# Will this change to a Trainium2 kernel pass its check?

The kernel runs 3 model parts in a row (dino, conformer, roberta) on the 8 cores of one Trainium2 chip. It is written with Tile and Bass and kept as a source tree under src/, which a build step joins into one file. The check builds it, runs it in the instruction-level simulator with the race detector on, and compares the outputs with a reference. The source before the change passes.

## The change

~~~diff
--- a/src/common/home.py
+++ b/src/common/home.py
@@ -18,19 +18,21 @@
                 if rank == 0:
                     for view, queue in zip(pair, (self.nc.sync, self.nc.scalar)):
                         self.apart.add(self.copy_out(view, queue))
-    def copy_out(self, view, queue=None):
-        return (queue or self.nc.sync).dma_start(out=view(self.out), in_=view(self.landed))
+    def copy_out(self, view, queue=None, src=None):
+        return (queue or self.nc.sync).dma_start(out=view(self.out), in_=view(self.landed) if src is None else src)
 class Backlog:
     def __init__(self, exchange):
         self.exchange, self.todo = exchange, []
-    def add(self, home, rows=128):
-        for lo in range(0, home.out.shape[0], rows):
-            self.todo.append((home, lambda t, lo=lo: t[lo : lo + rows, :]))
+    def add(self, home, rows=128, first=0):
+        for lo in range(first, home.out.shape[0], rows):
+            self.add_part(home, lambda t, lo=lo: t[lo : lo + rows, :])
+    def add_part(self, home, view, src=None):
+        self.todo.append(lambda: home.copy_out(view, src=src))
     def run(self, n=1, behind=None):
         now, self.todo = self.todo[:n], self.todo[n:]
         for _, rank in self.exchange.arms(ENG.SP):
             if rank == 0:
-                copies = [home.copy_out(view) for home, view in now]
+                copies = [copy() for copy in now]
                 if behind is not None:
                     follow(self.exchange.tc, copies[0], behind, "a quiet time of the queues begins here")
 
--- a/src/common/stream.py
+++ b/src/common/stream.py
@@ -1,7 +1,7 @@
 from src.common.names import BF16, P, bytes_of
 from src.common.order import follow
 RING = 8
-EASY, STEADY, BRISK = 2, 3, 5
+EASY, STEADY, BRISK = 2, 3, 7
 class Load:
     def __init__(self, name, shape, copies, tile=None):
         self.name, self.shape, self.copies, self.tile = name, list(shape), copies, tile
--- a/src/conformer/mlp_1.py
+++ b/src/conformer/mlp_1.py
@@ -94,5 +94,4 @@
         c.stream.upto(c.wp1.loads[3], depth=BRISK)
         beside()
         c.exchange.sent("p_sent", mlp.parts, block=True)
-    c.areas["x_in"].end()
 
--- a/src/dino/traffic.py
+++ b/src/dino/traffic.py
@@ -1,7 +1,7 @@
 from src.common.exchange import HALF, Transfer, crosses
 from src.common.home import HOME_SENT
 from src.common.names import CORES, DIE, P
-from src.dino.config import G, KH, KN, NC, NEXT_T, TG, output_tile
+from src.dino.config import G, KH, KN, NC, NEXT_D, NEXT_T, TG, output_tile
 from src.dino.plan import FPC, NFC, OUT_CHUNKS
 ATTENTION = (*(f"h{c}" for c in range(NC)), "gotA", "gotB")
 MLP = (
@@ -32,6 +32,12 @@
     to_pair(k, "x2", run(0), run(1))
 def first_run(rank, part):
     return 8 * (rank % 2 ^ part) + G * (rank // 2)
+def late_stores(k, next_x, backlog):
+    rows = DIE * P
+    for j, x in enumerate(next_x):
+        backlog.add_part(k.home, lambda t, j=j: t[j * P : (j + 1) * P, 0:NEXT_D], x[:])
+    backlog.add_part(k.home, lambda t: t[0:rows, NEXT_D:])
+    backlog.add(k.home, first=rows)
 def place(c, landed, rank):
     m0, n, part = OUT_CHUNKS[c]
     first, col = first_run(rank, part), output_tile(m0, rank % 2)
@@ -62,8 +68,16 @@
     acquire = [x[:, cols(side)] for x in next_x for side in range(2)]
     k.exchange.go_in_parts(Transfer(f"next{m0}", sends, acquire, engines=HALF, sent=HOME_SENT), part == 1)
 def send_home(k, behind):
-    chunks = range(len(OUT_CHUNKS))
-    copies = lambda landed, rank: [(0, place(c, landed, rank), k.rows[c][:]) for c in chunks]
-    k.exchange.go(k.home.transfer("rows", copies), behind=behind)
+    def copies(landed, rank):
+        for c, (m0, _, part) in enumerate(OUT_CHUNKS):
+            to, src = place(c, landed, rank), k.rows[c][:]
+            skip = DIE * P - TG * first_run(rank, part) if m0 < KN else 0
+            if skip <= 0:
+                yield 0, to, src
+            elif skip < G * TG:
+                g, skip = divmod(skip, TG)
+                assert g == G - 1
+                yield 0, to[skip:, g, :], src[skip:, g, :]
+    k.exchange.go(k.home.transfer("rows", lambda landed, rank: list(copies(landed, rank))), behind=behind)
     k.exchange.sent(HOME_SENT, [t[:] for t in k.rows], block=True)
 
--- a/src/schedule.py
+++ b/src/schedule.py
@@ -14,7 +14,7 @@
 from src.dino.ln2 import oproj_ln2_gate_up
 from src.dino.plan import Dino
 from src.dino.start import ln1_and_qk
-from src.dino.traffic import open_attention, open_mlp
+from src.dino.traffic import late_stores, open_attention, open_mlp
 from src.roberta.plan import Roberta
 from src.roberta.stages import layers
 from src.roberta.start import prepare
@@ -56,10 +56,11 @@
             self.stream.upto(self.conformer.f1down, behind=self.start.counted, depth=BRISK)
     def run_conformer(self):
         c = self.conformer
-        self.backlog.add(self.dino.home)
+        late_stores(self.dino, c.xs, self.backlog)
         open_early(c)
         mlp_1(c, self.start, lambda: self.backlog.run(3))
         attention(c, lambda: self.backlog.run(2))
+        c.areas["x_in"].end()
         self.roberta = Roberta(self.prog, self.ins[2], self.outs[2])
         open_late(c, self.roberta.x_in)
         convolution(c)
~~~

## Review

The diff moves the end of area x_in, adds late_stores and changes the order of output copies. From the schedule hunk: where do run_conformer and the stages around it call backlog.run and pass c.xs on?

~~~text
$ cat -n src/schedule.py | sed -n '24,100p'
24	        with tc.manual_schedule():
25	            schedule.run_dino()
26	            schedule.run_conformer()
27	            schedule.run_roberta()
28	class Schedule:
29	    def __init__(self, prog, ins, outs):
30	        self.prog, self.ins, self.outs = prog, ins, outs
31	        self.stream, self.backlog = prog.stream, prog.backlog
32	    def run_dino(self):
33	        k = self.dino = Dino(self.prog, self.ins[0], self.outs[0])
34	        k.place_attention()
35	        open_attention(k)
36	        ln1_and_qk(k)
37	        attend(k)
38	        k.place_mlp()
39	        self.conformer = Conformer(self.prog, self.ins[1], self.outs[1])
40	        open_mlp(k, self.conformer.xs)
41	        oproj_ln2_gate_up(k)
42	        rest_of_hidden(k)
43	        self.conformer.plan_loads()
44	        self.conformer.place()
45	        self.conformer.make_constants()
46	        self.stream.upto(self.conformer.f1up, depth=EASY)
47	        self.start = Start(self.conformer)
48	        mlp_down(k, self.conformer.xs, self.beside_down, self.start.turn)
49	    def beside_down(self, i):
50	        if i == 9:
51	            self.start.count_early(0, 1)
52	        if i == 10:
53	            self.start.count_early(2, 3)
54	            bank = self.dino.areas["down_ps"].tile([P, 1024], BF16, "vectors", tag="down")
55	            self.start.normalize(bank)
56	            self.stream.upto(self.conformer.f1down, behind=self.start.counted, depth=BRISK)
57	    def run_conformer(self):
58	        c = self.conformer
59	        self.backlog.add(self.dino.home)
60	        open_early(c)
61	        mlp_1(c, self.start, lambda: self.backlog.run(3))
62	        attention(c, lambda: self.backlog.run(2))
63	        self.roberta = Roberta(self.prog, self.ins[2], self.outs[2])
64	        open_late(c, self.roberta.x_in)
65	        convolution(c)
66	        mlp_2(c, self.roberta.x_in, self.beside_mlp_2)
67	        self.backlog.add(c.home)
68	    def beside_mlp_2(self, what):
69	        if what == "up":
70	            self.stream.upto(self.roberta.w[0, "w_v"], depth=BRISK)
71	            prepare(self.roberta)
72	        elif what == "rows":
73	            self.stream.upto(self.roberta.w[0, "w_up"], depth=STEADY)
74	    def run_roberta(self):
75	        layers(self.roberta, self.backlog.run)
~~~

run_conformer queues the copies at line 59, runs 3 and 2 of them inside mlp_1 and attention, and line 75 hands backlog.run to layers. Following those names: where do backlog, x_in, the xs tiles, and NEXT_D appear over src, so that the counts of copies and runs can be compared?

~~~text
$ grep -rnE 'backlog|x_in\b|\.xs\b|next_x\b|NEXT_D\b|NEXT_T\b' src
src/dino/down.py:19:def mlp_down(k, next_x, beside, ahead):
src/dino/down.py:37:                hand_over(k, c, next_x)
src/dino/traffic.py:4:from src.dino.config import G, KH, KN, NC, NEXT_T, TG, output_tile
src/dino/traffic.py:13:def open_mlp(k, next_x):
src/dino/traffic.py:14:    k.exchange.open([k.h2all[:], k.hid_got[:], k.x2h[:], k.home.landed, *(x[:] for x in next_x)], MLP)
src/dino/traffic.py:44:        for tile in range(NEXT_T // P):
src/dino/traffic.py:49:def hand_over(k, c, next_x):
src/dino/traffic.py:59:                to, src = next_x[core ^ tile], k.rows[c][at : at + size, g, :]
src/dino/traffic.py:62:    acquire = [x[:, cols(side)] for x in next_x for side in range(2)]
src/dino/config.py:22:NEXT_T, NEXT_D = 1024, 1024
src/dino/config.py:23:KN = NEXT_D // P // 2
src/dino/start.py:22:    k.areas["x_in"].end()
src/dino/start.py:127:        k.areas["x_in"].end(*(f"xt0_{i}" for i in range(3)), *(f"xt{c}" for c in range(1, NC)), "ln1_row")
src/dino/plan.py:10:    Area("x_in", 23),
src/dino/plan.py:38:        x_in, ins, keep = self.areas["x_in"], self.ins, self.areas["keep"]
src/dino/plan.py:41:        self.xt0 = [x_in.tile([P, D // 3], BF16, f"xt0_{i}") for i in range(3)]
src/dino/plan.py:42:        self.xt = [x_in.tile([P, D], BF16, f"xt{c}") for c in range(1, NC)]
src/dino/plan.py:48:        self.ln1_row = x_in.tile([2, D], BF16, "ln1_row")
src/dino/plan.py:51:        self.bias_row, bias_row = lone_row("bias_row", x_in, [row("b_q"), row("b_k"), row("b_v")], HD)
src/schedule.py:31:        self.stream, self.backlog = prog.stream, prog.backlog
src/schedule.py:40:        open_mlp(k, self.conformer.xs)
src/schedule.py:48:        mlp_down(k, self.conformer.xs, self.beside_down, self.start.turn)
src/schedule.py:59:        self.backlog.add(self.dino.home)
src/schedule.py:61:        mlp_1(c, self.start, lambda: self.backlog.run(3))
src/schedule.py:62:        attention(c, lambda: self.backlog.run(2))
src/schedule.py:64:        open_late(c, self.roberta.x_in)
src/schedule.py:66:        mlp_2(c, self.roberta.x_in, self.beside_mlp_2)
src/schedule.py:67:        self.backlog.add(c.home)
src/schedule.py:75:        layers(self.roberta, self.backlog.run)
src/common/program.py:13:        self.backlog = Backlog(self.exchange)
src/roberta/stages.py:28:        k.areas["x_in"].end()
src/roberta/start.py:19:        k.transpose(ps[:, j, :], k.x_in[:, X, feat(1, 2 * g + j)])
src/roberta/start.py:32:    x = k.x_in[:, swapped(k, X), :].rearrange("p o d -> p (o d)")
src/roberta/plan.py:8:    Area("x_in", 4),
src/roberta/plan.py:27:        self.x_in = self.areas["x_in"].tile([P, 2, D], BF16, "x_in")
src/conformer/traffic.py:20:def open_late(c, next_x):
src/conformer/traffic.py:22:    c.exchange.open([*recv, next_x[:, 1, :], c.home.landed], LATE)
src/conformer/traffic.py:50:def hand_over(c, next_x, i):
src/conformer/traffic.py:52:    own, peers = (next_x[:, j, lo : lo + n] for j in range(2))
src/conformer/mlp_1.py:14:        shares = self.c.xs[j][:].rearrange("p (side share n) -> p share side n", side=2, share=2)
(53 lines in all)
~~~

The grep gave backlog calls at schedule.py 59, 61, 62, 67 and 75, and an end of an x_in area at src/roberta/stages.py 28. Next, from line 75 of schedule.py: how many copies do the runs in layers take, and when, relative to the copies queued?

~~~text
$ cat -n src/roberta/stages.py | sed -n '1,66p'
1	from src.common.arena import BankQueue
2	from src.common.home import HOME_SENT
3	from src.common.names import ALU
4	from src.roberta.config import NL
5	from src.roberta.steps import Steps
6	from src.roberta.traffic import open_block
7	FIRST = """
8	    TA0 cA0@a kA0 TA1 cA1@a qA0 kA1 TA2 cA2@a qA1 kA2 TA3 cA3@a columns qA2 kA3 qA3 KeA0@a KeA1@a QeA0 QeA1
9	    VA0 VA1 TB0 cB0 TB1 cB1@a TB2 cB2 TB3 cB3@a VA2 VA3 VeA@a kB0 kB1 kB2 kB3 KeB0@a KeB1@a qB0 qB1 qB2 qB3
10	    QeB1 QeB0 VB0 VB1 SA1 MA1 SA0 MA0 VB2 VB3 mTA1 mcA1@a VeB@a STA1 PA1 SB0 mTA0 mcA0 STA0 PA0 MB0
11	    PVA1 DA1 mTB0 mcB0 PVA0 xTA1 xcA1@a DA0 STB0 xTA0 xcA0@a PB0 rsA SB1 RA1 OA10 OA11 uA1@a RA0 OA0 OA1 uA0@a
12	    MB1 mTB1 mcB1 PVB0 DB0 STB1 PB1 xTB0 xcB0@a rsB RB1 PVB1 DB1 aA1
13	    norm_columns xTB1 xcB1@a OB10 OB11 gelu uB1@a RB0 OB0 OB1 uB0@a aA0 w16@v gA nA0 z2@A1 z2@A0 tA0 nA1 tA1 eA4@a tA2 eA0 eA6
14	    eA1 eA7 eA2 eA3 upA eA5@a yA0 yA1 yA2 geA4 geA5 geA6 geA0 geA1 geA7 yA3 geA12 geA8 geA9 geA2 geA3 geA13
15	    geA10 geA14 geA15 geA11
16	"""
17	ATTENTION = """
18	    fuB1 VA0 QA2 QA0 KA2 VA1 KA0 VA2 QA1 KA1 QA3 QeA0@a faB0 faB1 {after_B} fgB@p fnB0 ftB0 fnB1 VA3 ftB1 feB4@a
19	    KA3 ftB2 frB@p feB5@a KeA1@a feB0 feB1 VB0 feB2 feB3 feB6 feB7 KB2 KB3 VeA KB0 KB1 QeA1 KeB1 VB1 SA1 KeA0@a
20	    KeB0@a MA1 SA0 MA0 VB2 RA0 QB0 QB1 QeB0@a VB3 VeB@a mTA1 mTA0 mcA0 mcA1@a SB0 MB0 STA0 PA0 STA1 PA1 QB2 mTB0
21	    mcB0 PVA0 DA0 QB3 QeB1@a PVA1 DA1 xTA0 xcA0@a STB0 PB0 SB1 xTA1 xcA1 OA0 RA1 OA1 uA0@a OA10 OA11 uA1@a MB1
22	    mTB1 mcB1 PVB0 DB0 STB1 PB1 RB1 xTB0 xcB0@a z1 PVB1 DB1 aA0 {after_A} z1 xTB1 xcB1@a RB0 aA1 gA@p nA0 nA1
23	    OB10 OB11 gelu uB1@a OB0 OB1 {warm} tA0 tA1 tA2 eA0 uB0 eA1 eA6 eA2 eA7 eA4@a eA5@a eA3 upA yA0 geA0 geA1 geA2 geA3
24	    yA1 geA4 yA2 geA8 geA9 geA5 geA10 yA3 geA11 geA6 geA7 geA12 geA13 geA14 geA15
25	"""
26	def ffn(k, steps, layer, store):
27	    if layer == 0:
28	        k.areas["x_in"].end()
29	        k.areas["raw"].end()
30	        scratch = k.consts.scratch[:, 0:1]
31	        k.nc.gpsimd.tensor_tensor(out=scratch, in0=scratch, in1=scratch, op=ALU.add)
32	    steps("w10 rA aB0 aB1 gB nB0 nB1" if layer == 0 else "w14 rA aB0 aB1 gB@p nB0 nB1")
33	    steps("DNA0 DNA1 tB0 eB0 eB1 eB2 eB3 tB1 tB2 eB4 eB5 eB6 eB7 DNA2")
34	    steps.ffn.up(1, range(0, 2))
35	    steps("DNA3 fuA0 fuA1 rB")
36	    steps.ffn.up(1, range(2, 4))
37	    steps("w6")
38	    if layer == 0:
39	        store(4)
40	    steps.ffn.up_pipeline(1, range(4, 9))
41	    steps("faA0 faA1 fgA@p fnA0 fnA1 frA@p")
42	    steps.ffn.up(1, range(9, 10))
43	    steps.ffn.up_pipeline(1, range(10, 15))
44	    steps.ffn.up(1, range(15, 16))
45	    steps("exp dnB0 dnB1 dnB2 dnB3 fuB0 ftA0 feA0 feA1 feA2 feA3 ftA1 ftA2 feA4@a feA5@a feA6@a feA7@a")
46	    steps("dnB10 dnB11 dnB12 dnB13")
47	def last_ffn(k, steps, store):
48	    steps("rA aB0 aB1 gB@p nB0 nB1")
49	    steps("dnA0 dnA1 dnA2 dnA3 fuA0 tB0 eB0 eB1 eB2 eB3 tB1 tB2 eB4 eB5 eB6 eB7")
50	    steps("dnA10 dnA11 dnA12 dnA13 fuA1 rB faA0 faA1 fgA@p")
51	    store(8, k.last_pe)
52	    steps.norm(1, 0).finish_half()
53	    steps.ffn.up(1, range(0, 1))
54	    steps.ffn.up_pipeline(1, range(1, 15))
55	    steps.ffn.up(1, range(15, 16))
56	    steps("exp_ln dnB0 dnB1 dnB2 dnB3 fuB0 dnB20 dnB21 dnB22 dnB23 fuB2 faB0 dnB30 dnB31 dnB32 dnB33 fuB3 faB2 faB3")
57	    steps("fgB@x")
58	    steps.norm(1, 1).finish_half()
59	def layers(k, store):
60	    k.banks = BankQueue(k.arena.psum)
61	    open_block(k)
62	    k.spread_rows()
63	    steps = None
64	    for layer in range(NL):
65	        steps = Steps(k, layer, steps)
66	        if layer == 0:
~~~

The dino/traffic.py lines 44 to 62 that the grep showed decide which core and tile the next rows reach. Next, from the late_stores hunk: what does each next_x tile on core 0 hold, and what do place() and send_home address?

~~~text
$ cat -n src/dino/traffic.py | sed -n '1,70p'
1	from src.common.exchange import HALF, Transfer, crosses
2	from src.common.home import HOME_SENT
3	from src.common.names import CORES, DIE, P
4	from src.dino.config import G, KH, KN, NC, NEXT_T, TG, output_tile
5	from src.dino.plan import FPC, NFC, OUT_CHUNKS
6	ATTENTION = (*(f"h{c}" for c in range(NC)), "gotA", "gotB")
7	MLP = (
8	    "ln2_0", "ln2_1", *(f"hid{c}" for c in range(NFC)), "x2", "rows", HOME_SENT,
9	    *sorted({f"next{m0}" for m0, _, _ in OUT_CHUNKS if m0 < KN}),
10	)
11	def open_attention(k):
12	    k.exchange.open([k.h[:], k.gotA[:], k.gotB[:]], ATTENTION)
13	def open_mlp(k, next_x):
14	    k.exchange.open([k.h2all[:], k.hid_got[:], k.x2h[:], k.home.landed, *(x[:] for x in next_x)], MLP)
15	def to_pair(k, sem, *copies):
16	    k.exchange.go(Transfer.across(sem, 1, *copies))
17	def exchange_heads(k):
18	    pattern = "R p (S t) -> S p R t"
19	    k.exchange.all_to_all("gotA", k.gotA[:], k.mixA[:], pattern)
20	    k.exchange.all_to_all("gotB", k.gotB[0 : P // 2], k.mixB[:], pattern)
21	    return k.nc.vector.tensor_copy(k.gotB[P // 2 : P, 0::2, :], k.gotB[0 : P // 2, 1::2, :])
22	def send_hidden(k, c):
23	    f = slice(c * FPC, (c + 1) * FPC)
24	    to_pair(k, f"hid{c}", *((k.hid_got[:, 1 - side, f, :], k.hid[:, side, f, :]) for side in range(2)))
25	def output_runs(side):
26	    return (0, KN, KN * side), (KN, KH - KN, 2 * KN + (KH - KN) * side)
27	def send_residual(k):
28	    def run(i):
29	        m, n, _ = output_runs(0)[i]
30	        first = lambda rank: output_runs(1 - rank % 2)[i][2]
31	        return k.x2h[:, 1, m : m + n], lambda rank: k.x2[:, first(rank) : first(rank) + n, :]
32	    to_pair(k, "x2", run(0), run(1))
33	def first_run(rank, part):
34	    return 8 * (rank % 2 ^ part) + G * (rank // 2)
35	def place(c, landed, rank):
36	    m0, n, part = OUT_CHUNKS[c]
37	    first, col = first_run(rank, part), output_tile(m0, rank % 2)
38	    runs = landed.rearrange("(s p) n -> p s n", p=TG)
39	    return runs[:, first : first + G, col * P : (col + n) * P]
40	def pieces(rank, part):
41	    found = []
42	    for g in range(G):
43	        first = TG * (first_run(rank, part) + g)
44	        for tile in range(NEXT_T // P):
45	            lo, hi = max(first, P * tile), min(first + TG, P * (tile + 1))
46	            if lo < hi:
47	                found.append((tile, lo - P * tile, g, lo - first, hi - lo))
48	    return found
49	def hand_over(k, c, next_x):
50	    m0, n, part = OUT_CHUNKS[c]
51	    if m0 >= KN:
52	        return
53	    cols = lambda side: slice(output_tile(m0, side) * P, (output_tile(m0, side) + n) * P)
54	    def sends(rank):
55	        copies = []
56	        for tile, row, g, at, size in sorted(pieces(rank, part), key=lambda piece: -piece[-1]):
57	            first = tile // DIE * DIE
58	            for core in range(first, first + DIE):
59	                to, src = next_x[core ^ tile], k.rows[c][at : at + size, g, :]
60	                copies.append((core, to[row : row + size, cols(rank % 2)], src))
61	        return sorted(copies, key=lambda copy: not crosses(rank, copy[0]))
62	    acquire = [x[:, cols(side)] for x in next_x for side in range(2)]
63	    k.exchange.go_in_parts(Transfer(f"next{m0}", sends, acquire, engines=HALF, sent=HOME_SENT), part == 1)
64	def send_home(k, behind):
65	    chunks = range(len(OUT_CHUNKS))
66	    copies = lambda landed, rank: [(0, place(c, landed, rank), k.rows[c][:]) for c in chunks]
67	    k.exchange.go(k.home.transfer("rows", copies), behind=behind)
68	    k.exchange.sent(HOME_SENT, [t[:] for t in k.rows], block=True)
~~~

stages.py printed store(4) at line 39 and store(8, k.last_pe) at line 51; traffic.py showed next_x indexed by core ^ tile, and the diff builds skip on TG, G and DIE. Next, from those names: what are their values, and what does output_tile give?

~~~text
$ cat -n src/dino/config.py | sed -n '1,50p'
1	from src.common.names import CORES, EVERY_CORE, P
2	T = 1152
3	NT = T // P
4	D = 1536
5	KT = D // P
6	H = 3
7	E = 64
8	HD = H * E
9	F = 4096
10	TH = T // 2
11	TL = T // CORES
12	G = 2
13	TG = TL // G
14	FH = F // 2
15	FT = FH // P
16	KH = KT // 2
17	EPS = 1e-6
18	CHUNKS = ((0, P), (P, P), (2 * P, P), (3 * P, P), (4 * P, E))
19	NC = len(CHUNKS)
20	COL_Q01, COL_QK2, COL_K01, COL_V = 0, P, 2 * P, 3 * P
21	BIAS_Q01, BIAS_K01, BIAS_QK2, BIAS_V01, BIAS_V2 = range(5)
22	NEXT_T, NEXT_D = 1024, 1024
23	KN = NEXT_D // P // 2
24	def chunk_at(c, peer):
25	    first, n = CHUNKS[c]
26	    if peer:
27	        first = TH if c == NC - 1 else TH + E + first
28	    return slice(first, first + n)
29	def output_tile(m, side):
30	    return KN * side + m if m < KN else 2 * KN + (KH - KN) * side + m - KN
31	def input_shard_spec() -> dict[str, tuple]:
32	    by_head = (None, EVERY_CORE)
33	    return {
34	        "x": ("hbm", None),
35	        "w_q": by_head,
36	        "w_k": by_head,
37	        "w_v": by_head,
38	        "b_q": (EVERY_CORE,),
39	        "b_k": (EVERY_CORE,),
40	        "b_v": (EVERY_CORE,),
41	        "w_gate": (None, "hbm"),
42	        "w_up": (None, "hbm"),
43	        "b_gate": ("hbm",),
44	        "b_up": ("hbm",),
45	    }
~~~

The store calls in ffn are at line 39, within layer 0, and in last_ffn at line 51; the loop in layers continues beyond line 66. Next, from that loop: where else is store called, and do the runs cover every queued copy?

~~~text
$ cat -n src/roberta/stages.py | sed -n '59,118p'
59	def layers(k, store):
60	    k.banks = BankQueue(k.arena.psum)
61	    open_block(k)
62	    k.spread_rows()
63	    steps = None
64	    for layer in range(NL):
65	        steps = Steps(k, layer, steps)
66	        if layer == 0:
67	            steps(FIRST)
68	        else:
69	            k.banks.order()
70	            after_B, after_A, warm = ("w16@v", "w16@v", "z2@A0 z2@A1") if layer == 1 else ("w16@v", "w12@v", "z3")
71	            steps(ATTENTION.format(after_A=after_A, after_B=after_B, warm=warm))
72	        if layer < NL - 1:
73	            ffn(k, steps, layer, store)
74	        else:
75	            last_ffn(k, steps, store)
76	    k.exchange.sent(HOME_SENT, [t[:] for t in k.fin.values()], block=True)
~~~

The mlp_1.py hunk removes the x_in end, and the grep line 14 there shows c.xs being read. Next, from that hunk: who reads the xs tiles, and at what lines do beside() and the stream loads stand?

~~~text
$ cat -n src/conformer/mlp_1.py | sed -n '1,80p'
1	from src.common.names import ACTF, ALU, BF16, P
2	from src.common.norm import SQRT
3	from src.common.stream import BRISK
4	from src.common.turns import of_tile, run_of
5	from src.conformer.config import FIRST_TURN, SLOTS, D, NT, TAPS
6	from src.conformer.mlp import Mlp
7	from src.conformer.norm import keep_warm, moments, turn_of
8	def turn_slot(c, j, m):
9	    return turn_of(c, f"x{j}", m, "g_f1", "b_f1", lambda k: c.h[j][:, k, :])
10	class Start:
11	    def __init__(self, c):
12	        self.c, self.moments = c, {}
13	    def _count(self, j, share):
14	        shares = self.c.xs[j][:].rearrange("p (side share n) -> p share side n", side=2, share=2)
15	        return self.moments[j].count(shares[:, share])
16	    def count_early(self, *slots):
17	        for j in slots:
18	            self.moments[j] = moments(self.c, at_once=SLOTS)
19	            self._count(j, 0)
20	    def count(self, j):
21	        last = self._count(j, 1)
22	        self.moments[j].aggregate()
23	        return last
24	    def normalize(self, bank):
25	        c = self.c
26	        c.prog.preload(ACTF.Sqrt)
27	        c.vec.make(0, bank, c.consts.ident, c.areas["parameters"])
28	        self.counted = self.count(0)
29	        self.moments[0].invert(SQRT)
30	        self.own = turn_slot(c, 0, self.moments[0])
31	        self.own.normalize(run_of(0, FIRST_TURN[0][0]), c.xs[0][:, run_of(0, FIRST_TURN[0][0])])
32	    def turn(self):
33	        keep_warm(self.c, 2, (self.counted,))
34	        tiles = range(FIRST_TURN[0][0])
35	        self.own.turn(tiles)
36	        for k in tiles:
37	            self.own.read(k, FIRST_TURN[0][1])
38	        return self.counted
39	def mlp_1(c, start, beside):
40	    nc = c.nc
41	    with c.areas["mlp"] as c.ph:
42	        mlp = c.mlp = Mlp(c, "f1", c.f1up, c.f1down, "b_f1up")
43	        turns, count = {}, start.count
44	        def normed(j):
45	            start.moments[j].invert(SQRT)
46	            turns[j] = turn_slot(c, j, start.moments[j])
47	            return turns[j].normalize(slice(0, D), c.xs[j][:])
48	        def turned(j, act=True):
49	            for k in (0, 4):
50	                turns[j].turn(range(k, k + 4))
51	            for k in range(NT):
52	                turns[j].read(k, act and k >= 4)
53	        own, partner = mlp.up_begin(0), mlp.up_begin(1)
54	        c.diag = c.areas["taps"].tile([P, TAPS * NT, P], BF16, "diag")
55	        def first(k):
56	            if k < 4:
57	                own.by_k(k)
58	            if k == 1:
59	                count(1)
60	            if k == 3:
61	                normed(1)
62	                c.stream.upto(c.wo_loads[-1], depth=BRISK)
63	        start.own.in_step(of_tile(c.xs[0]), FIRST_TURN, first, begun=True)
64	        turned(1)
65	        for sums, k in ((own, 4), (own, 5), (partner, 0), (partner, 1), (partner, 2)):
66	            sums.by_k(k)
67	        count(2)
68	        normed(2)
69	        for sums, k in ((own, 6), (partner, 3), (own, 7), (partner, 4)):
70	            sums.by_k(k)
71	        count(3)
72	        turned(2)
73	        partner.by_k(5, 6, 7)
74	        normed(3)
75	        c.turn_block(2)
76	        c.prog.preload(ACTF.Silu)
77	        mlp.silu(0, own)
78	        mlp.silu(1, partner)
79	        c.double_rotary()
80	        mlp.up_slot(2, lambda: turned(3, act=False))
~~~

config.py gives T 1152 and D 1536 and imports P; with DIE*P rows taken first, late_stores queues tiles, one column part and row blocks, against runs of 3, 2, 4 and 8 seen so far. From the home.py hunk: what shape has out, and does anything drain leftover copies?

~~~text
$ cat -n src/common/home.py | sed -n '1,45p'
1	from src.common.exchange import Transfer
2	from src.common.names import BF16, ENG
3	from src.common.order import Apart, follow
4	HOME_SENT = "home_sent"
5	class Home:
6	    def __init__(self, exchange, layer, out):
7	        self.exchange, self.nc = exchange, exchange.nc
8	        self.out = out[:, :]
9	        self.landed = exchange.nc.dram_tensor(f"{layer}_landed", list(out.shape), BF16)[:, :]
10	        self.apart = Apart(exchange.tc, "no two stores write the same part of the output")
11	    def transfer(self, sem, copies, part=lambda landed: landed):
12	        sends = lambda rank: copies(self.landed, rank)
13	        return Transfer(sem, sends, acquire=[part(self.landed)], sent=HOME_SENT)
14	    def store(self, *views):
15	        for i in range(0, len(views), 2):
16	            pair = views[i : i + 2]
17	            for _, rank in self.exchange.arms(*(ENG.SP, ENG.Activation)[: len(pair)]):
18	                if rank == 0:
19	                    for view, queue in zip(pair, (self.nc.sync, self.nc.scalar)):
20	                        self.apart.add(self.copy_out(view, queue))
21	    def copy_out(self, view, queue=None):
22	        return (queue or self.nc.sync).dma_start(out=view(self.out), in_=view(self.landed))
23	class Backlog:
24	    def __init__(self, exchange):
25	        self.exchange, self.todo = exchange, []
26	    def add(self, home, rows=128):
27	        for lo in range(0, home.out.shape[0], rows):
28	            self.todo.append((home, lambda t, lo=lo: t[lo : lo + rows, :]))
29	    def run(self, n=1, behind=None):
30	        now, self.todo = self.todo[:n], self.todo[n:]
31	        for _, rank in self.exchange.arms(ENG.SP):
32	            if rank == 0:
33	                copies = [home.copy_out(view) for home, view in now]
34	                if behind is not None:
35	                    follow(self.exchange.tc, copies[0], behind, "a quiet time of the queues begins here")
~~~

mlp_1.py lines 41 to 80 show c.xs being read by count and normed but end before the beside call of the hunk. Following the names DIE, SLOTS, T and Home: how large are the outputs?

~~~text
$ grep -rnE 'beside\(\)|^(DIE|SLOTS|NL|T|D|P|CORES|NT)\b.*=|^[A-Z_, ]*\b(DIE|SLOTS)\b.* = |Home\(|Apart\(|\bxs =|\.todo|store\(|HOME_SENT|\.copy_out|xs\[|\.landed\b' src
src/dino/sidejobs.py:27:        def store():
src/dino/sidejobs.py:36:        self.run(lambda: k.vec.turn(bank, k.consts.ident), lambda: k.vec.store(k.areas["keep"]))
src/dino/sidejobs.py:43:            def store():
src/dino/sidejobs.py:63:        def store():
src/dino/traffic.py:2:from src.common.home import HOME_SENT
src/dino/traffic.py:8:    "ln2_0", "ln2_1", *(f"hid{c}" for c in range(NFC)), "x2", "rows", HOME_SENT,
src/dino/traffic.py:14:    k.exchange.open([k.h2all[:], k.hid_got[:], k.x2h[:], k.home.landed, *(x[:] for x in next_x)], MLP)
src/dino/traffic.py:63:    k.exchange.go_in_parts(Transfer(f"next{m0}", sends, acquire, engines=HALF, sent=HOME_SENT), part == 1)
src/dino/traffic.py:68:    k.exchange.sent(HOME_SENT, [t[:] for t in k.rows], block=True)
src/dino/config.py:2:T = 1152
src/dino/config.py:3:NT = T // P
src/dino/config.py:4:D = 1536
src/dino/start.py:52:        first.store(0, on_act=True)
src/dino/start.py:53:        first.store(1, on_act=True)
src/dino/start.py:69:        chunks[1].store(0, on_act=True)
src/dino/start.py:70:        chunks[1].store(1, on_act=False)
src/dino/start.py:74:        q_first.store()
src/dino/start.py:112:        chunks[c].store(0, on_act=True)
src/dino/start.py:114:            projection.store()
src/dino/start.py:121:        chunks[c].store(1, on_act=False)
src/dino/start.py:160:        v[0].store()
src/dino/start.py:165:        v[1].store()
src/dino/start.py:175:            v[t].store()
src/dino/projections.py:28:    def store(self):
src/dino/projections.py:34:        Projection(k, name, c, peer, banks).store()
src/dino/projections.py:47:    def store(self):
src/dino/ln2.py:8:SLOTS = CORES + CORES // 2
src/dino/ln2.py:112:        gate_up_store(k, f, [0], accs)
src/dino/ln1.py:36:    def store(self, half, on_act):
src/dino/gate_up.py:20:def gate_up_store(k, f, sets, accs):
src/dino/gate_up.py:45:    gate_up_store(k, f, sets, accs)
src/common/home.py:4:HOME_SENT = "home_sent"
src/common/home.py:9:        self.landed = exchange.nc.dram_tensor(f"{layer}_landed", list(out.shape), BF16)[:, :]
src/common/home.py:10:        self.apart = Apart(exchange.tc, "no two stores write the same part of the output")
src/common/home.py:12:        sends = lambda rank: copies(self.landed, rank)
src/common/home.py:13:        return Transfer(sem, sends, acquire=[part(self.landed)], sent=HOME_SENT)
src/common/home.py:14:    def store(self, *views):
src/common/home.py:20:                        self.apart.add(self.copy_out(view, queue))
src/common/home.py:22:        return (queue or self.nc.sync).dma_start(out=view(self.out), in_=view(self.landed))
src/common/home.py:25:        self.exchange, self.todo = exchange, []
(86 lines in all)
~~~

home.py shows that Backlog.run slices the list and that out has the layer's row count; no draining line stands in lines 1 to 35. The lines shown are cut off before the conformer lines. Following beside, home and xs there: how often is beside called, and how many rows and tiles exist?

~~~text
$ grep -rnE 'beside|\bhome\b|Home\(|^[A-Z_, ]*\b(T|D|NT|SLOTS|CORES)\b[A-Z_, ]* = |xs = |self\.x\b|x_in|self\.outs|\bxs\b.*tile' src/conformer
src/conformer/traffic.py:2:from src.common.home import HOME_SENT
src/conformer/traffic.py:22:    c.exchange.open([*recv, next_x[:, 1, :], c.home.landed], LATE)
src/conformer/traffic.py:54:    home = lambda landed, rank: [(0, landed[P * rank : P * (rank + 1), lo : lo + n], own)]
src/conformer/traffic.py:56:    c.exchange.go_in_parts(c.home.transfer("out", home), i == len(OUT_GROUPS) - 1)
src/conformer/config.py:2:D = 1024
src/conformer/config.py:3:NT = D // P
src/conformer/config.py:6:SLOTS = 4
src/conformer/mlp_1.py:39:def mlp_1(c, start, beside):
src/conformer/mlp_1.py:95:        beside()
src/conformer/mlp_1.py:97:    c.areas["x_in"].end()
src/conformer/mlp.py:40:    def down_others(self, sent, beside=None):
src/conformer/mlp.py:53:                    if beside and not half and i < 2:
src/conformer/mlp.py:54:                        beside()
src/conformer/mlp.py:58:            if beside:
src/conformer/mlp_2.py:1:from src.common.home import HOME_SENT
src/conformer/mlp_2.py:8:def mlp_2(c, next_x, beside):
src/conformer/mlp_2.py:18:        beside("up")
src/conformer/mlp_2.py:30:        beside("rows")
src/conformer/plan.py:13:    Area("x_in", 8),
src/conformer/plan.py:39:        self.xs = [self.areas["x_in"].tile([P, D], BF16, f"x_{j}") for j in range(SLOTS)]
src/conformer/plan.py:68:        self.x = keep.tile([P, D], F32, "x")
src/conformer/attention.py:100:def attention(c, beside):
src/conformer/attention.py:114:            beside()
~~~

For the other factors: what are DIE and P, where does any further store or todo call on the backlog stand, and which lines in common create Home?

~~~text
$ grep -rnE '^([A-Z_]+, )*(DIE|P|NL|CORES|T)(, [A-Z_]+)* = |Home\(|\bstore\(|\.todo|Backlog|\bstore\b.*=' src/common
src/common/home.py:14:    def store(self, *views):
src/common/home.py:23:class Backlog:
src/common/home.py:25:        self.exchange, self.todo = exchange, []
src/common/home.py:28:            self.todo.append((home, lambda t, lo=lo: t[lo : lo + rows, :]))
src/common/home.py:30:        now, self.todo = self.todo[:n], self.todo[n:]
src/common/stream.py:57:        self.todo, self.sections, self.issued = [], [], 0
src/common/stream.py:61:            self.todo += w.loads
src/common/stream.py:65:        self._run(self.todo.index(weight.loads[-1]) + 1, behind, depth)
src/common/stream.py:69:            kib -= self.todo[n].kib
src/common/stream.py:74:            self._issue(self.todo.pop(0), self.held if behind is None else behind, depth)
src/common/names.py:7:P = 128
src/common/names.py:8:CORES = 8
src/common/names.py:9:DIE = 4
src/common/vectors.py:25:    def store(self, lease):
src/common/vectors.py:43:        self.blocks[i].store(lease)
src/common/program.py:4:from src.common.home import Backlog, Home
src/common/program.py:13:        self.backlog = Backlog(self.exchange)
src/common/program.py:32:        self.home = Home(prog.exchange, name, out)
~~~

DIE is 4, P is 128, SLOTS is 4, and conformer/traffic.py line 54 lands P rows per rank. Backlog.run takes up to n entries from the front of the list and starts those copies. The grep put one beside() in attention.py at line 114. Following it: is that call inside a loop, and how often does it run two copies?

~~~text
$ cat -n src/conformer/attention.py | sed -n '96,140p'
96	        sums.mm(2, s, last=s == 1)
97	    c.wo.end()
98	    sums.count(2)
99	    return sums
100	def attention(c, beside):
101	    with c.areas["attention"] as c.ph:
102	        haT = c.ph.tile([P, NT, P], BF16, "haT")
103	        k_acc = bank_slices([c.acc2("kacc")], P, 4)
104	        keys = Columns(c.nc, k_acc, 4, lambda k, h: c.wk(k, h * P, P), lambda k: haT[:, k, :], NT)
105	        turn_of(c, "a", c.m, "g_a", "b_a", lambda k: haT[:, k, :]).in_step(of_tile(c.x), PLAIN_TURN, keys.by_k)
106	        sends = [c.ph.tile([P, CORES, P], BF16, f"{t}_send") for t in "qk"] + [c.ph.tile([P, D], BF16, "v_send")]
107	        c.prog.preload(ACTF.Exp)
108	        judge = Judge(c)
109	        project(c, haT, k_acc, sends, judge)
110	        c.mixed = c.ph.tile([P, CORES, P], BF16, "mixed")
111	        c.exchange.sent("q_sent", [sends[0][:]], block=True)
112	        def on_sent(last):
113	            c.stream.upto(c.wp2, behind=last, depth=BRISK)
114	            beside()
115	        sums = attend(c, judge, on_sent)
116	        keep_warm(c, 2, sums.moments.counts[2:])
117	        c.m = sums.moments.finish(SQRT)
118	        sums.save(1, 2)
119	        c.exchange.sent("mix_sent", [c.mixed[:]], block=True)
~~~

attention.py lines 112 to 114 show one beside() inside on_sent, passed to attend at line 115; those lines do not show how often attend calls it, likely once. Copies: 4 xs tiles, 1 column part, 5 blocks from 512 to 1152, then 8 conformer blocks, making 18; runs 3+2+4+8 make 17. Does the output then miss one copy?

## Verdict

1. The change splits the Dino output: rows 0 to 511, columns below 1024, come from the xs tiles, the rest from landed. Before, 1152/128 = 9 copies were queued (schedule.py:59, home.py:26-28, dino/config.py:2).
2. Now late_stores queues 4 xs copies (SLOTS = 4), 1 column copy, and (1152-512)/128 = 5 blocks: 10. The conformer adds likely 8 at schedule.py:67 (conformer/traffic.py:54 lands P rows for each of CORES = 8 ranks).
3. The runs stay 3 (schedule.py:61, mlp_1.py:95), 2 (attention.py:114, if attend calls on_sent once, likely), 4 (roberta/stages.py:38-39, layer 0) and 8 (stages.py:51): 17. Before, 9+8 = 17; now 10+8 = 18. Backlog.run takes up to n entries from the front (home.py:30), and the src grep for backlog shows no later drain. The last conformer block, rows 896 to 1023, is never copied to out. This weighs most and fires.
4. The xs tiles hold the right rows: hand_over sends tile to next_x[core ^ tile] (traffic.py:59), so on core 0 index j is tile j.
5. Open: who shares the bytes of x_in until its later end, what BRISK 7 does to queue order, and what orders the xs reads against later owners.
6. Also open: whether the simulator starts outputs as zero or NaN. A missing block likely shows as wrong values.

Forecast: wrong values.

## The check

~~~text
tile_stack_dino_conformer_roberta_b.py: 48 modules, 3615 lines
Relative error of output 0 in the simulator: 2.994e-03
Relative error of output 1 in the simulator: 3.536e-01
Relative error of output 2 in the simulator: 7.072e-03
E   AssertionError: relative error 3.536041e-01 > 2e-2 in output 1
E   assert 0.3536040570101041 < 0.02
1 failed
~~~

## Finding the cause

Yes, the output misses one copy: output 1 errs by 0.3536, the root of 1/8, the size left by one unwritten block out of eight, while outputs 0 and 2 pass. That agrees with 18 copies against 17 taken, and with one call of on_sent in attend. Does taking 5 copies in layer 0 of Roberta restore the last conformer block?

The message names output 1, the conformer's, with relative error 0.3536, which is the square root of 1/8: one of its 8 row blocks is likely unwritten. In the changed src/schedule.py, late_stores replaces backlog.add(self.dino.home) and queues 4 + 1 + 5 = 10 Dino copies where 9 stood. The runs stayed at 3 in mlp_1, 2 in attention, store(4) in ffn of src/roberta/stages.py (line 39, layer 0) and store(8, k.last_pe) in last_ffn (line 51). The first three take 9, so one Dino block is still at the head when last_ffn takes 8: that block and 7 conformer blocks. Backlog.run slices the list and nothing later drains it, so the copy of rows 896 to 1023 of the conformer output is never issued.

~~~diff
--- a/src/roberta/stages.py
+++ b/src/roberta/stages.py
@@ -36,7 +36,7 @@
     steps.ffn.up(1, range(2, 4))
     steps("w6")
     if layer == 0:
-        store(4)
+        store(5)
     steps.ffn.up_pipeline(1, range(4, 9))
     steps("faA0 faA1 fgA@p fnA0 fnA1 frA@p")
     steps.ffn.up(1, range(9, 10))
~~~

The check likely passes: 3 + 2 + 5 takes the 10 Dino copies, and store(8, k.last_pe) then takes the 8 conformer blocks. Output 1 should fall below 2e-2, with outputs 0 and 2 unchanged near 3.0e-03 and 7.1e-03.

~~~text
tile_stack_dino_conformer_roberta_b.py: 48 modules, 3615 lines
Relative error of output 0 in the simulator: 2.994e-03
Relative error of output 1 in the simulator: 4.661e-03
Relative error of output 2 in the simulator: 7.072e-03
1 passed
~~~

## Why

In src/schedule.py, late_stores replaced backlog.add(self.dino.home), so Dino's output went from 9 queued copies to 10: 4 xs tiles, 1 column part and 5 row blocks. With 8 conformer blocks that made 18, but the backlog calls still took 3 in mlp_1, 2 in attention, then 4 and 8 in src/roberta/stages.py: 17. Backlog.run takes from the front, so by queue order the copy left over was the last conformer block. The check gave error 0.3536 in output 1, close to the square root of 1/8, without naming a block. Changing only store(4) to store(5) brought output 1 to 4.661e-03, and the check passed.

Here the check passed when the backlog calls took as many copies as were queued, 17 or 18, and output 1 failed when they took 17 of 18.

Read before the verdict: src/schedule.py:24-100, src/roberta/stages.py:1-66, src/dino/traffic.py:1-70, src/dino/config.py:1-50, src/roberta/stages.py:59-118, src/conformer/mlp_1.py:1-80, src/common/home.py:1-45, src/conformer/attention.py:96-140.
